# Will this change to a Trainium2 kernel pass its check?

The kernel runs 3 model parts in a row (whispe, codegen350, persimmon) on the 8 cores of one Trainium2 chip. It is written with Tile and Bass and kept as a source tree under src/, which a build step joins into one file. The check builds it, runs it in the instruction-level simulator with the race detector on, and compares the outputs with a reference. The source before the change passes.

## The change

~~~diff
--- a/src/whispe/norm_a.py
+++ b/src/whispe/norm_a.py
@@ -4,7 +4,7 @@
 from src.whispe.config import TILES
 PER = BLOCK // P
 BANKS = ((4, 5), (6, 7))
-ON_ACT = (1, 3)
+ON_ACT = (1, 3, 5)
 FIRST, NEXT = 3.3, 0.85
 def load(kit):
     x = kit.ins["whispe_x"]
~~~

## Review

The change adds index 5 to ON_ACT in src/whispe/norm_a.py, next to PER, BANKS, FIRST and NEXT. The question: where does that file use ON_ACT, and which tiles, banks and engines hang on it?

~~~text
$ cat -n src/whispe/norm_a.py | sed -n '1,80p'
1	from src.common.dims import ACTF, ALU, BF16, BLOCK, KT, P, WIDTH
2	from src.common.norms import Norm, halves
3	from src.common.planner import ACT, DVE, PE, POOL, Op, act, dve
4	from src.whispe.config import TILES
5	PER = BLOCK // P
6	BANKS = ((4, 5), (6, 7))
7	ON_ACT = (1, 3)
8	FIRST, NEXT = 3.3, 0.85
9	def load(kit):
10	    x = kit.ins["whispe_x"]
11	    kit.live.x = [kit.sb("whispe.x") for _ in range(TILES)]
12	    for t, tile in enumerate(kit.live.x):
13	        kit.stream.fetch(tile, [(tile[:], x[t * P : (t + 1) * P, :])], kit.nc.sync)
14	    kit.live.h = kit.sb("whispe.h")
15	class Tile:
16	    def __init__(self, kit, t, block):
17	        self.kit, self.t, self.block, self.x = kit, t, block, kit.live.x[t]
18	        self.norm, self.n = Norm(kit, "whispe.ln", 0, P), kit.sb("whispe.n")
19	    def flip(self):
20	        t = self.t % PER
21	        for k in range(KT):
22	            out = self.block.banks()[k // 4][:, k % 4, t * P : (t + 1) * P]
23	            self.kit.nc.tensor.transpose(out, self.n[:, k * P : (k + 1) * P], self.kit.consts.eye)
24	    def ops(self):
25	        norm, x, n, at, rank = self.norm, self.x[:], self.n[:], FIRST + NEXT * self.t, self.t
26	        if self.t in ON_ACT:
27	            a = Op(ACT, act(WIDTH), lambda: norm.total(x, n), [], rank, ready=at)
28	            b = Op(POOL, 0.2, lambda: norm.center_sum(WIDTH), [a], rank)
29	            c = Op(ACT, act(WIDTH), lambda: norm.squares(x, n), [b], rank)
30	            d = Op(POOL, 0.3, lambda: norm.spread(WIDTH), [c], rank)
31	            out, last, center = [a, b, c, d], d, Op(ACT, act(WIDTH), lambda: norm.center_act(n, x), [], rank)
32	        else:
33	            last = Op(DVE, 1.55, lambda: norm.stats(halves(x)), [], rank, ready=at)
34	            out, center = [last], Op(DVE, 0.5, lambda: norm.center(n, x), [], rank)
35	        root = Op(POOL, 0.75, norm.root, [last], rank)
36	        center.after = [root]
37	        self.root = root
38	        self.flipped = Op(PE, 0.9, self.flip, [center], rank)
39	        return out + [root, center, self.flipped]
40	class Block:
41	    def __init__(self, kit, j):
42	        self.kit, self.j, self.ps = kit, j, None
43	        self.tiles = [Tile(kit, t, self) for t in range(PER * j, PER * (j + 1))]
44	    def banks(self):
45	        if not self.ps:
46	            self.ps = [self.kit.ps("whispe.turn", [b], (P, 4, BLOCK), dtype=BF16) for b in BANKS[self.j % 2]]
47	        return self.ps
48	    def put(self, k):
49	        nc, out = self.kit.nc, self.kit.live.h[:, k, self.j * BLOCK : (self.j + 1) * BLOCK]
50	        src, g, b = self.ps[k // 4][:, k % 4, :], self.kit.vecs.col("whispe_g_a", k), self.kit.vecs.col("whispe_b_a", k)
51	        if k // 4:
52	            nc.vector.tensor_scalar(out, src, g, b, ALU.mult, ALU.add)
53	        else:
54	            nc.scalar.activation(out, src, ACTF.Identity, bias=b, scale=g)
55	    def ops(self, needs):
56	        out = [op for t in self.tiles for op in t.ops()]
57	        flips = [t.flipped for t in self.tiles]
58	        self.roots = [t.root for t in self.tiles]
59	        self.puts = [Op(DVE if k // 4 else ACT, dve(BLOCK) if k // 4 else act(BLOCK), lambda k=k: self.put(k), flips + needs, PER * self.j + 1) for k in range(KT)]
60	        return out + self.puts
~~~

Lines 26 to 34 show that a listed tile runs total, center_sum, squares, spread and center_act from ops labelled ACT and POOL, while another tile runs stats and center from ops labelled DVE. The question: what do these Norm methods in src/common/norms.py read, write and allocate, and on which engines?

~~~text
$ cat -n src/common/norms.py | sed -n '1,80p'
1	from src.common.dims import ACTF, ALU, COLS, EPS
2	def halves(x):
3	    return [x[:, c : c + COLS] for c in range(0, x.shape[1], COLS)]
4	class Norm:
5	    def __init__(self, kit, name, lo, hi):
6	        self.kit, self.lo, self.hi = kit, lo, hi
7	        self.raw, self.mv = kit.sb(name + ".raw"), kit.sb(name + ".mv")
8	        self.mean, self.var, self.eps, self.neg, self.rstd, self.shift = (self.mv[lo:hi, i : i + 1] for i in range(6))
9	    def stats(self, parts):
10	        for c, part in enumerate(parts):
11	            self.part(c, part)
12	        self.whole()
13	    def part(self, c, x):
14	        self.kit.nc.vector.bn_stats(self.raw[self.lo : self.hi, c, :], x)
15	    def whole(self):
16	        nc, rows = self.kit.nc, slice(self.lo, self.hi)
17	        nc.vector.bn_aggr(self.mv[rows, 0:2], self.raw[rows])
18	        nc.vector.tensor_scalar(self.eps, self.var, EPS, None, ALU.add)
19	    def total(self, x, junk):
20	        self.kit.nc.scalar.activation(junk, x, ACTF.Identity, accum_out=self.mean)
21	    def center_sum(self, n):
22	        self.kit.nc.gpsimd.tensor_scalar(self.neg, self.mean, -1.0 / n, None, ALU.mult)
23	    def squares(self, x, junk):
24	        self.kit.nc.scalar.activation(junk, x, ACTF.Square, bias=self.neg, accum_out=self.var)
25	    def spread(self, n):
26	        self.kit.nc.gpsimd.tensor_scalar(self.eps, self.var, 1.0 / n, EPS, ALU.mult, ALU.add)
27	        self.kit.nc.gpsimd.tensor_scalar(self.mean, self.neg, -1.0, None, ALU.mult)
28	    def root(self):
29	        nc = self.kit.nc
30	        nc.gpsimd.tensor_tensor(self.rstd, self.eps, self.kit.consts.power[self.lo : self.hi, :], ALU.pow)
31	        nc.gpsimd.tensor_scalar(self.shift, self.mean, self.rstd, -1.0, ALU.mult, ALU.mult)
32	    def center(self, out, x):
33	        self.kit.nc.vector.tensor_scalar(out, x, self.mean, self.rstd, ALU.subtract, ALU.mult)
34	    def center_act(self, out, x):
35	        self.kit.nc.scalar.activation(out, x, ACTF.Identity, bias=self.shift, scale=self.rstd)
~~~

In norms.py the scalar path writes n as junk in total and squares before center_act, reads mean, var, neg and shift from mv, and leaves raw unwritten. Hazards: slots of whispe.n, mv and raw, reuse of banks 4 to 7, engine order, deadlock with other work, and tile waits. The question: which lines of src name whispe tiles or norm_a?

~~~text
$ grep -rnE 'whispe\.(x|h|n|ln|turn)|norm_a|live\.x|live\.h\b' src
src/whispe/norm_a.py:11:    kit.live.x = [kit.sb("whispe.x") for _ in range(TILES)]
src/whispe/norm_a.py:12:    for t, tile in enumerate(kit.live.x):
src/whispe/norm_a.py:14:    kit.live.h = kit.sb("whispe.h")
src/whispe/norm_a.py:17:        self.kit, self.t, self.block, self.x = kit, t, block, kit.live.x[t]
src/whispe/norm_a.py:18:        self.norm, self.n = Norm(kit, "whispe.ln", 0, P), kit.sb("whispe.n")
src/whispe/norm_a.py:46:            self.ps = [self.kit.ps("whispe.turn", [b], (P, 4, BLOCK), dtype=BF16) for b in BANKS[self.j % 2]]
src/whispe/norm_a.py:49:        nc, out = self.kit.nc, self.kit.live.h[:, k, self.j * BLOCK : (self.j + 1) * BLOCK]
src/whispe/plan.py:8:    Buf("whispe.x", (P, WIDTH), BF16, BEGIN, BEGIN, TILES),
src/whispe/plan.py:9:    Buf("whispe.n", (P, WIDTH), BF16, BEGIN, BEGIN, 4),
src/whispe/plan.py:10:    Buf("whispe.ln.raw", (P, 2, 6), F32, BEGIN, BEGIN, TILES),
src/whispe/plan.py:11:    Buf("whispe.ln.mv", (P, 6), F32, BEGIN, BEGIN, TILES),
src/whispe/plan.py:12:    Buf("whispe.h", (P, KT, TOKENS), BF16, BEGIN, BEGIN),
src/whispe/plan.py:16:    Buf("whispe.neg", (P, 2), BF16, BEGIN, BEGIN, 6),
src/whispe/plan.py:23:    Buf("whispe.xo", (ROWS + 1, WIDTH), BF16, BEGIN, OUT),
src/whispe/plan.py:24:    Buf("whispe.hi", (ROWS + 1, WIDTH), BF16, BEGIN, FFN),
src/whispe/plan.py:26:    Buf("whispe.lnm.raw", (ROWS, 2, 6), F32, OUT, OUT),
src/whispe/plan.py:27:    Buf("whispe.lnm.mv", (ROWS, 6), F32, OUT, OUT),
src/whispe/plan.py:28:    Buf("whispe.n2", (ROWS, WIDTH), BF16, OUT, OUT),
src/whispe/plan.py:29:    Buf("whispe.h2", (P, KT, ROWS), BF16, OUT, FFN),
src/whispe/plan.py:30:    Buf("whispe.hid", (P, 4, ROWS), BF16, FFN, FFN, 3),
src/whispe/begin.py:4:from src.whispe import attend, norm_a, out_proj, qkv
src/whispe/begin.py:10:    norm_a.load(kit)
src/whispe/begin.py:26:        block = norm_a.Block(kit, j)
src/whispe/ffn.py:13:        self.hid = [kit.sb("whispe.hid") for _ in UP]
src/whispe/out_proj.py:9:    live.xo, live.hi, live.lo = kit.sb("whispe.xo"), kit.sb("whispe.hi"), kit.sb("whispe.lo")
src/whispe/out_proj.py:14:    for tile, at, name in ((live.xo, ROWS, "whispe_b_o"), (live.hi, ROWS, "whispe_b_down"), (live.y0, ROWS, "codegen350_b_down"), (live.y1, 2 * OWN, "persimmon_b_down")):
src/whispe/out_proj.py:20:    kit.nc.gpsimd.dma_start(out=kit.live.xo[t * HALF : (t + 1) * HALF, :], in_=rows)
src/whispe/out_proj.py:25:        rhs = live.xo[: ROWS + 1, n * COLS : (n + 1) * COLS]
src/whispe/out_proj.py:40:    norm, n2 = Norm(kit, "whispe.lnm", 0, ROWS), kit.sb("whispe.n2")
src/whispe/out_proj.py:46:    live.h2 = kit.sb("whispe.h2")
src/whispe/qkv.py:12:        nc, h, w = self.kit.nc, self.kit.live.h, self.kit.stream.get("whispe.qkv")
src/codegen350/flow.py:20:    live.h, live.hid, live.mix = kit.sb("codegen350.h"), kit.sb("codegen350.hid"), kit.sb("codegen350.mix")
src/codegen350/enter.py:40:        out = self.kit.live.h[:, k, self.j * BLOCK : (self.j + 1) * BLOCK]
src/codegen350/up.py:14:            rhs = kit.live.h[:, k, self.j * BLOCK : (self.j + 1) * BLOCK]
src/codegen350/qkv.py:20:            rhs = self.kit.live.h[:, k, self.span]
src/codegen350/qkv.py:56:            lhs = self.kit.live.h[:, k, first : first + P]
~~~

The grep gave four slots for whispe.n and TILES slots for whispe.x, whispe.ln.raw and whispe.ln.mv in src/whispe/plan.py. The new junk writes of tile 5 thus matter to slot reuse of whispe.n. The question: which lines of src define Op, act, dve, the engine labels ACT and POOL, and the functions that order or emit ops?

~~~text
$ grep -rnE 'class Op|def (act|dve|plan|emit|order|run|sb|ps)\b|^(ACT|DVE|PE|POOL)|planner|TILES =|BLOCK =|WIDTH =|COLS =|KT =' src
src/schedule.py:23:def run(tc, ins, outs):
src/common/kit.py:15:    def sb(self, name):
src/common/kit.py:17:    def ps(self, name, banks, shape, **kw):
src/common/arena.py:17:def plan(bufs, stages):
src/common/pipe.py:1:from src.common.planner import ACT, DVE, PE
src/common/pipe.py:22:    def run(self, engine, call, tiles, needs=(), mark=True):
src/common/dims.py:5:BLOCK = 256
src/common/dims.py:8:WIDTH = 1024
src/common/dims.py:9:KT = WIDTH // P
src/common/dims.py:11:COLS = 512
src/common/dims.py:16:ACTF = mybir.ActivationFunctionType
src/common/heads.py:3:from src.common.planner import ACT, DVE, NET, PE, TABLE, Op, act, dve, pe
src/common/planner.py:3:PE, ACT, DVE, POOL, SP, NET = "PE", "ACT", "DVE", "POOL", "SP", "NET"
src/common/planner.py:8:def act(n, count=1):
src/common/planner.py:10:def dve(n, count=1):
src/common/planner.py:15:class Op:
src/common/planner.py:26:def order(ops, pools):
src/common/planner.py:54:def emit(ops, pools):
src/whispe/config.py:6:TILES = TOKENS // P
src/whispe/norm_a.py:3:from src.common.planner import ACT, DVE, PE, POOL, Op, act, dve
src/whispe/norm_a.py:5:PER = BLOCK // P
src/whispe/finish.py:4:def run(kit):
src/whispe/begin.py:2:from src.common import planner, softmax
src/whispe/begin.py:3:from src.common.planner import PE, POOL, Op
src/whispe/begin.py:21:def run(kit, first, channel):
src/whispe/begin.py:39:    planner.emit(ops + attend.ops(kit, channel, queries, keys, values), attend.SHAPE.pools())
src/whispe/ffn.py:3:from src.common.planner import ACT, PE
src/whispe/ffn.py:6:PER = CHUNK // P
src/whispe/ffn.py:50:def run(kit):
src/whispe/out_proj.py:27:def run(kit, fill):
src/whispe/qkv.py:2:from src.common.planner import ACT, DVE, PE, Op, act, dve, pe
src/persimmon/down.py:3:from src.common.planner import ACT, DVE, PE
src/persimmon/down.py:7:def run(kit, i, channel):
src/persimmon/flow.py:9:def run(kit):
src/persimmon/merge.py:2:from src.common.planner import ACT, DVE, PE, Op, act
src/persimmon/enter.py:6:from src.common.planner import ACT, DVE, NET, PE, POOL, Op, act, dve, net, pe
src/persimmon/up.py:3:from src.common.planner import ACT, DVE, PE
src/persimmon/up.py:9:def run(kit):
src/persimmon/finish.py:4:BANKS, HALF_COLS = (0, 2), COLS // 2
src/persimmon/finish.py:13:def run(kit, i):
(54 lines in all)
~~~

The grep put order and emit in src/common/planner.py. The question: how does order place ops on the engines, and what does emit then issue?

~~~text
$ cat -n src/common/planner.py | sed -n '1,80p'
1	from collections import defaultdict
2	from dataclasses import dataclass, field
3	PE, ACT, DVE, POOL, SP, NET = "PE", "ACT", "DVE", "POOL", "SP", "NET"
4	HOP = 0.08
5	TABLE = 1.3
6	def pe(*columns):
7	    return sum(n / 1950 + 0.01 for n in columns)
8	def act(n, count=1):
9	    return count * (0.2 + n * 0.00083)
10	def dve(n, count=1):
11	    return count * (0.08 + n * 0.00104)
12	def net(megabytes):
13	    return 3.5 + 3 * megabytes
14	@dataclass(eq=False)
15	class Op:
16	    engine: str
17	    cost: float
18	    emit: object
19	    after: list = field(default_factory=list)
20	    rank: float = 0.0
21	    patience: float = 0.0
22	    pool: str = None
23	    frees: list = field(default_factory=list)
24	    ready: float = 0.0
25	    behind: list = field(default_factory=list)
26	def order(ops, pools):
27	    end, begun, busy, takes, freed_by = {}, {}, defaultdict(float), defaultdict(list), {}
28	    for op in ops:
29	        for taker in op.frees:
30	            freed_by[taker] = op
31	    left, out = list(ops), []
32	    def start(op):
33	        if any(a not in end for a in op.after + op.behind):
34	            return None
35	        at = max([busy[op.engine], op.ready] + [begun[a] + 0.01 for a in op.behind] + [end[a] + (HOP if a.engine != op.engine else 0.0) for a in op.after])
36	        if op.pool and len(takes[op.pool]) >= pools[op.pool]:
37	            last = freed_by[takes[op.pool][-pools[op.pool]]]
38	            if last not in end:
39	                return None
40	            at = max(at, end[last] + HOP)
41	        return at
42	    while left:
43	        starts = [(at + op.patience, op.rank, at, i) for i, op in enumerate(left) if (at := start(op)) is not None]
44	        assert starts, "the stage's work waits for itself"
45	        _, _, at, i = min(starts)
46	        op = left.pop(i)
47	        begun[op], end[op] = at, at + op.cost
48	        busy[op.engine] = end[op]
49	        if op.pool:
50	            takes[op.pool].append(op)
51	        out.append((at, op))
52	    out.sort(key=lambda x: x[0])
53	    return out, max(end.values())
54	def emit(ops, pools):
55	    ordered, length = order(ops, pools)
56	    for _, op in ordered:
57	        op.emit()
58	    print("PLAN", len(ops), round(length, 2))
59	    return length
~~~

Lines 26 to 59 of planner.py sort by simulated start and emit in that order; slots of whispe.n are not among the terms of that start. Tile 5's total could then be emitted before tile 1's flip. The question: does src/common/arena.py, whose plan the earlier grep listed, reuse slots by rotation, and does it place the tile at the moment of the call or at first use?

~~~text
$ cat -n src/common/arena.py | sed -n '1,80p'
1	from dataclasses import dataclass
2	from math import prod
3	from src.common.dims import BANK, BF16, F32
4	LIMIT = 207 * 1024
5	@dataclass(frozen=True)
6	class Buf:
7	    name: str
8	    shape: tuple
9	    dtype: object
10	    first: str
11	    last: str
12	    count: int = 1
13	    @property
14	    def bytes(self):
15	        size = prod(self.shape[1:]) * (2 if self.dtype is BF16 else 4)
16	        return -(-size // 32) * 32
17	def plan(bufs, stages):
18	    at = {s: i for i, s in enumerate(stages)}
19	    slots = [(b, i) for b in bufs for i in range(b.count)]
20	    slots.sort(key=lambda x: (-(at[x[0].last] - at[x[0].first] + 1) * x[0].bytes, x[0].name, x[1]))
21	    placed, out = [], {}
22	    for b, i in slots:
23	        lo, hi = at[b.first], at[b.last]
24	        assert lo <= hi, b
25	        taken = sorted((o, o + n) for o, n, l, h in placed if l <= hi and lo <= h)
26	        off = 0
27	        for s, e in taken:
28	            if off + b.bytes <= s:
29	                break
30	            off = max(off, e)
31	        placed.append((off, b.bytes, lo, hi))
32	        out[b.name, i] = off
33	    top = max(o + n for o, n, _, _ in placed)
34	    assert top <= LIMIT, f"the plan needs {top} bytes per partition"
35	    return out
36	class Arena:
37	    def __init__(self, tc, bufs, stages):
38	        self.bufs = {b.name: b for b in bufs}
39	        assert len(self.bufs) == len(bufs)
40	        self.offsets = plan(bufs, stages)
41	        self.at = {s: i for i, s in enumerate(stages)}
42	        self.now = 0
43	        self.turn = {}
44	        self.tc = tc
45	    def open(self, stack):
46	        self.sbuf = stack.enter_context(self.tc.sbuf_pool(name="arena", bufs=1))
47	        self.psum = stack.enter_context(self.tc.psum_pool(name="banks", bufs=1))
48	        return self
49	    def stage(self, name):
50	        assert self.at[name] >= self.now
51	        self.now = self.at[name]
52	    def take(self, name):
53	        b = self.bufs[name]
54	        assert self.at[b.first] <= self.now <= self.at[b.last], f"{name} is not planned for stage {self.now}"
55	        n = self.turn[name] = self.turn.get(name, -1) + 1
56	        return self.sbuf.tile(list(b.shape), b.dtype, name=f"{name}_{n}".replace(".", "_"), offset=self.offsets[name, n % b.count])
57	    def bank(self, name, index, shape, dtype=F32):
58	        n = self.turn[name] = self.turn.get(name, -1) + 1
59	        return self.psum.tile(list(shape), dtype, name=f"{name}_{n}".replace(".", "_"), offset=index * BANK)
60	    def turn_of(self, name, banks, shape, dtype=F32):
61	        n = self.turn.get(name, -1) + 1
62	        return self.bank(name, banks[n % len(banks)], shape, dtype)
~~~

In arena.py line 55 counts n up and line 56 makes a tile at the call, at the fixed offset of slot n modulo count, so with four slots whispe.n_4 and whispe.n_0 share an offset, and n_5 shares with n_1. The question: when does src/whispe/begin.py construct the blocks, and which ops stand beside them?

~~~text
$ cat -n src/whispe/begin.py | sed -n '1,60p'
1	from src.codegen350 import angles
2	from src.common import planner, softmax
3	from src.common.planner import PE, POOL, Op
4	from src.whispe import attend, norm_a, out_proj, qkv
5	from src.whispe.config import BLOCKS, TILES
6	AHEAD = 11
7	def loads(kit, rest):
8	    nc = kit.nc
9	    out_proj.begin(kit)
10	    norm_a.load(kit)
11	    kit.stream.pump(1)
12	    b_v = kit.live.b_v = kit.sb("whispe.b_v")
13	    kit.stream.fetch(b_v, [(b_v[:], kit.ins["whispe_b_v"][:].partition_broadcast(128))], nc.sync)
14	    kit.stream.pump(2)
15	    kit.consts.load(kit, "early")
16	    rest.load(nc.sync)
17	    angles.load(kit, nc.sync)
18	    kit.stream.pump(2)
19	    out_proj.load(kit)
20	    kit.stream.pump(AHEAD - 4)
21	def run(kit, first, channel):
22	    softmax.operands(kit, "whispe", kit.nc.vector.memset)
23	    ops = [Op(PE, 0.4, lambda: first.turn(0), ready=5.0, rank=1.5)]
24	    queries, keys, values = [], [], []
25	    for j in range(BLOCKS):
26	        block = norm_a.Block(kit, j)
27	        ops += block.ops(ops[:1])
28	        mine, q, k, v = qkv.block(kit, j, block.puts)
29	        ops += mine
30	        queries.append(q)
31	        keys += k
32	        values += v
33	        roots = block.roots
34	    ones = Op(POOL, 1.6, lambda: softmax.ones(kit, kit.nc.gpsimd.memset), list(roots), 25)
35	    ops.append(ones)
36	    for t in range(TILES):
37	        ops.append(Op(POOL, 1.1 if t else 6.0, lambda t=t: out_proj.own_rows(kit, t), [ones], 30))
38	    keys.append(ones)
39	    planner.emit(ops + attend.ops(kit, channel, queries, keys, values), attend.SHAPE.pools())
~~~

begin.py builds every block before line 39 emits. The slot question also turns on the number of tiles. The question: which value do TOKENS, P, CHUNK and TILES take in src, and does TILES exceed index 5?

~~~text
$ grep -rnE '^(TOKENS|P|TILES|CHUNK|BANK|P, .*)\b.*=' src
src/common/dims.py:2:P = 128
src/common/dims.py:12:BANK = 2048
src/whispe/config.py:3:TOKENS = 768
src/whispe/config.py:6:TILES = TOKENS // P
src/whispe/config.py:8:CHUNK = 512
src/persimmon/merge.py:4:BANK = 5
src/codegen350/config.py:3:TOKENS = 512
src/codegen350/config.py:6:TILES = TOKENS // P
~~~

TOKENS 768 over P 128 gives six tiles, so index 5 exists, and n_5 is thus created at n_1's offset before either is written. The question: which lines in docs outside the chip pages explain how a tile at a chosen offset displaces another tile?

~~~text
$ grep -rnE '(tile|pool)[^|]{0,60}`?offset=|evict|displac|bufs=1[^|]{0,80}offset|at (an|the same) offset|first write waits' docs
(library or docs, not printed)
~~~

The docs grep pointed to docs/trainium-docs/programming-models/02-tile.md lines 48 to 61, where the first write of a tile placed by offset waits for the last use of tiles written before on its bytes. The question: which users does that wait cover?

~~~text
$ cat -n docs/trainium-docs/programming-models/02-tile.md | sed -n '44,72p'
(library or docs, not printed)
~~~

02-tile.md lines 48 to 64 show that the first write of n_5 waits for the last use of n_1 if n_1 was written earlier. So the emitted place of tile 5's total against the work on n_1 matters. The question: does src/schedule.py set a mode that lets Tile move instructions on an engine, or does it keep the emitted order?

~~~text
$ cat -n src/schedule.py | sed -n '1,60p'
1	from contextlib import ExitStack
2	from concourse import mybir
3	from src.codegen350 import config as config2, flow as flow2, plan as plan2
4	from src.common import consts, stream, vecs
5	from src.common.arena import Buf
6	from src.common.dims import BF16, CORES, F32, P, WIDTH
7	from src.common.kit import Kit
8	from src.persimmon import config as config3, flow as flow3, plan as plan3
9	from src.whispe import begin, config, flow, plan
10	ENGINES = {mybir.EngineType.SP, mybir.EngineType.PE, mybir.EngineType.Activation, mybir.EngineType.DVE, mybir.EngineType.Pool}
11	STAGES = plan.STAGES + plan2.STAGES + plan3.STAGES
12	FIRST, LAST = STAGES[0], STAGES[-1]
13	SHARED = [
14	    *consts.bufs({"early": (FIRST, plan.OUT), "late": (plan.FFN, plan2.ENTER)}, FIRST, LAST),
15	    *vecs.bufs("vecs1", FIRST, FIRST),
16	    *vecs.bufs("vecs2", FIRST, LAST),
17	    Buf("warm.act", (P, 1), F32, FIRST, LAST),
18	    Buf("y0", (config.ROWS + 1, WIDTH), BF16, FIRST, LAST),
19	    Buf("y0all", (config.ROWS, CORES, WIDTH), BF16, plan2.RUN, plan2.RUN),
20	    Buf("y1", (config2.ROWS + 1, config3.IN), BF16, FIRST, LAST),
21	    Buf("y1all", (config2.ROWS, CORES, WIDTH), BF16, plan3.UP, LAST),
22	]
23	def run(tc, ins, outs):
24	    with ExitStack() as stack:
25	        loads = config.loads(ins) + config2.loads(ins) + config3.loads(ins)
26	        bufs = SHARED + stream.bufs(loads, FIRST) + plan.BUFS + plan2.BUFS + plan3.BUFS
27	        kit = Kit(tc, ins, outs, bufs, STAGES, loads)
28	        kit.arena.open(stack)
29	        with tc.manual_schedule(engines=ENGINES):
30	            everything(kit)
31	def everything(kit):
32	    groups = [vecs.Vecs(kit, "vecs1", config.FIRST_COLUMNS), vecs.Vecs(kit, "vecs2", config.COLUMNS + config2.COLUMNS + config3.COLUMNS)]
33	    kit.vecs = vecs.Groups(groups)
34	    groups[0].load(kit.nc.scalar)
35	    kit.consts = consts.Consts(kit)
36	    begin.loads(kit, groups[1])
37	    flow.attention(kit, groups)
38	    flow.mlp(kit)
39	    flow2.run(kit)
40	    flow3.run(kit)
~~~

schedule.py line 29 wraps everything in manual_schedule with the five engines of ENGINES, Activation among them. The question: which lines of 02-tile.md say whether manual_schedule keeps program order on an engine, and what a wait on later work does?

~~~text
$ grep -rnE 'manual_schedule|Deadlock|program order' docs/trainium-docs/programming-models/02-tile.md
(library or docs, not printed)
~~~

Lines 184 and 206 of 02-tile.md say that inside the region listed engines keep the written order, and that needing a slot which only later work on that engine frees stops the build. Plan order puts tile 5's total first. The question for the check: does the build stop on tile 5's total waiting for n_1?

## Verdict

1. The change moves tile 5 from stats and center to total, squares and center_act on ACT. norms.py line 20 makes total write n as junk, so n_5 is first written by total.
2. plan.py line 9 gives whispe.n four slots; arena.py line 56 puts n_5 on n_1's bytes. planner.py does not model that slot.
3. Before: n_5 was first written by center, after stats and root. DVE worked through stats4 (7.05 to 8.60), center2 (to 9.10) and stats5 (to 10.65). POOL ran root4 from 10.13 to 10.88 and root5 to 11.63, so center5 could not start before 11.71. flip1 starts at 10.29, so it was emitted first.
4. Now on ACT: total1 4.15 to 5.20; total3 5.85 to 6.90, since root0 holds POOL until 5.68 and squares1 is ready only at 5.96; squares1 to 7.95; squares3 (rank 3 before 5) to 9.00.
5. spread1 runs 8.03 to 8.33, root1 to 9.08, so center_act1 can start at 9.16. total5, ready since 7.55, starts at 9.00 and is emitted first.
6. Puts need both flips, so they do not fill ACT; begin.py line 39 hands attention the queries and keys.
7. schedule.py line 29 fixes that order. total5 waits for flip1, the last use of n_1; flip1 needs center_act1, which stands behind total5: a cycle.
8. Tile 4 on n_0 is safe: flip0 starts at 7.13, center4 at 10.96, since root4 stands behind spread3 and root3 on POOL. Offsets and banks are unchanged. Open: whether Tile handles the rewrite of n_1 differently; a refusal for deadlock weighs most.

Forecast: deadlock.

## The check

~~~text
tile_stack_whispe_codegen350_persimmon.py: 47 modules, 1694 lines
E   concourse.bass_interp.DeadlockException: Deadlock detected!
E   Tile ring0_1_1015 (needed by I-4318, InstRemoteWaitInc from src/common/stream.py:27) is waiting for a slot of tag 'offset=90112 bytes=8192 bufs=1 align_bytes=32' of pool 'arena' (bufs=1); all of that tag's slots are held by ring0_0_152.
E   Tile whispe_n_5_324 (needed by I-387, InstActivation from src/common/norms.py:20) is waiting for a slot of tag 'offset=116736 bytes=2048 bufs=1 align_bytes=32' of pool 'arena' (bufs=1); all of that tag's slots are held by whispe_n_1_312.
E   If the tiles on a line above must be live at the same time, raise bufs= for their tag or give some of them another tag.
E   If tiles on the same bytes must be live at the same time, give one of them other bytes, for example with offset= or a larger ring window.
Core 0 deadlocked waiting for tile slot ring0_1_1015 (space=SB, bytes=1048576, tag=Some("offset=90112 bytes=8192 bufs=1 align_bytes=32_arena_95")) in I-4318
Core 0 deadlocked waiting for tile slot whispe_n_5_324 (space=SB, bytes=262144, tag=Some("offset=116736 bytes=2048 bufs=1 align_bytes=32_arena_95")) in I-387
(cores stuck: [0]; every core's waits and its program are in check.log)
1 failed
~~~

## Finding the cause

The message answers yes: whispe_n_5 at norms.py line 20 waits for the bytes held by whispe_n_1, a cycle of the scheduler at the build. Two more slots for whispe.n would remove the sharing. The question: which buffers does src/whispe/plan.py place in stage BEGIN, and how large are they?

~~~text
$ cat -n src/whispe/plan.py | sed -n '1,40p'
1	from src.common.arena import Buf
2	from src.common.dims import BF16, BLOCK, CORES, F32, KT, P, WIDTH
3	from src.common.heads import PITCH
4	from src.whispe.config import ROWS, TILES, TOKENS
5	STAGES = ["whispe.begin", "whispe.out", "whispe.ffn"]
6	BEGIN, OUT, FFN = STAGES
7	BUFS = [
8	    Buf("whispe.x", (P, WIDTH), BF16, BEGIN, BEGIN, TILES),
9	    Buf("whispe.n", (P, WIDTH), BF16, BEGIN, BEGIN, 4),
10	    Buf("whispe.ln.raw", (P, 2, 6), F32, BEGIN, BEGIN, TILES),
11	    Buf("whispe.ln.mv", (P, 6), F32, BEGIN, BEGIN, TILES),
12	    Buf("whispe.h", (P, KT, TOKENS), BF16, BEGIN, BEGIN),
13	    Buf("whispe.b_v", (P, P), BF16, BEGIN, BEGIN),
14	    *[Buf(f"whispe.{x}{h}", (P, TOKENS), BF16, BEGIN, BEGIN) for x in "qk" for h in range(2)],
15	    Buf("whispe.v", (P, TILES, 2, PITCH), BF16, BEGIN, BEGIN),
16	    Buf("whispe.neg", (P, 2), BF16, BEGIN, BEGIN, 6),
17	    Buf("whispe.max", (P, 2), F32, BEGIN, BEGIN, 12),
18	    Buf("whispe.p", (P, 2, BLOCK), BF16, BEGIN, BEGIN, 9),
19	    Buf("whispe.rec", (P, 4, 1), F32, BEGIN, BEGIN, 4),
20	    Buf("whispe.rows", (P, 2, P), BF16, BEGIN, BEGIN, 3),
21	    Buf("whispe.mixed", (ROWS, CORES, P), BF16, BEGIN, OUT),
22	    Buf("whispe.mix", (P, KT, ROWS), BF16, OUT, OUT),
23	    Buf("whispe.xo", (ROWS + 1, WIDTH), BF16, BEGIN, OUT),
24	    Buf("whispe.hi", (ROWS + 1, WIDTH), BF16, BEGIN, FFN),
25	    Buf("whispe.lo", (ROWS, WIDTH), BF16, BEGIN, FFN),
26	    Buf("whispe.lnm.raw", (ROWS, 2, 6), F32, OUT, OUT),
27	    Buf("whispe.lnm.mv", (ROWS, 6), F32, OUT, OUT),
28	    Buf("whispe.n2", (ROWS, WIDTH), BF16, OUT, OUT),
29	    Buf("whispe.h2", (P, KT, ROWS), BF16, OUT, FFN),
30	    Buf("whispe.hid", (P, 4, ROWS), BF16, FFN, FFN, 3),
31	]
~~~

plan.py lines 8 to 25, all but line 22, give the BEGIN buffers, with x at six slots of 2048 bytes and n at four; the message puts n_1 at offset 116736. The question: which Buf lines elsewhere in src also live in the first stage, so that two more slots of 2048 bytes can be set against the 211968 of arena.py line 4?

~~~text
$ grep -rnE 'Buf\(|STAGES = |FIRST, LAST|RING|WINDOW|window' src
src/schedule.py:11:STAGES = plan.STAGES + plan2.STAGES + plan3.STAGES
src/schedule.py:12:FIRST, LAST = STAGES[0], STAGES[-1]
src/schedule.py:14:    *consts.bufs({"early": (FIRST, plan.OUT), "late": (plan.FFN, plan2.ENTER)}, FIRST, LAST),
src/schedule.py:16:    *vecs.bufs("vecs2", FIRST, LAST),
src/schedule.py:17:    Buf("warm.act", (P, 1), F32, FIRST, LAST),
src/schedule.py:18:    Buf("y0", (config.ROWS + 1, WIDTH), BF16, FIRST, LAST),
src/schedule.py:19:    Buf("y0all", (config.ROWS, CORES, WIDTH), BF16, plan2.RUN, plan2.RUN),
src/schedule.py:20:    Buf("y1", (config2.ROWS + 1, config3.IN), BF16, FIRST, LAST),
src/schedule.py:21:    Buf("y1all", (config2.ROWS, CORES, WIDTH), BF16, plan3.UP, LAST),
src/common/vecs.py:4:    return [Buf(f"{group}.rows", (P, P), BF16, first, first), Buf(f"{group}.cols", (P, P), F32, first, last), Buf(f"{group}.cols16", (P, P), BF16, first, last)]
src/common/stream.py:19:    return [Buf(f"ring{s}", (P, SLOT), BF16, first, loads[s::SLOTS][-1].last) for s in range(SLOTS)]
src/common/consts.py:39:        out += [Buf(f"consts.{group}.raw", (P, _wide(group) + 1), F32, load, cast), Buf(f"consts.{group}", (P, _wide(group)), BF16, load, last)]
src/common/consts.py:40:    out += [Buf("eye", (P, P), BF16, first, last), Buf("ones", (P, COLS), BF16, first, last)]
src/common/consts.py:41:    return out + [Buf("rest", (P, 1), F32, spans["late"][1], last), Buf("power", (P, 1), F32, first, last)]
src/whispe/plan.py:5:STAGES = ["whispe.begin", "whispe.out", "whispe.ffn"]
src/whispe/plan.py:8:    Buf("whispe.x", (P, WIDTH), BF16, BEGIN, BEGIN, TILES),
src/whispe/plan.py:9:    Buf("whispe.n", (P, WIDTH), BF16, BEGIN, BEGIN, 4),
src/whispe/plan.py:10:    Buf("whispe.ln.raw", (P, 2, 6), F32, BEGIN, BEGIN, TILES),
src/whispe/plan.py:11:    Buf("whispe.ln.mv", (P, 6), F32, BEGIN, BEGIN, TILES),
src/whispe/plan.py:12:    Buf("whispe.h", (P, KT, TOKENS), BF16, BEGIN, BEGIN),
src/whispe/plan.py:13:    Buf("whispe.b_v", (P, P), BF16, BEGIN, BEGIN),
src/whispe/plan.py:14:    *[Buf(f"whispe.{x}{h}", (P, TOKENS), BF16, BEGIN, BEGIN) for x in "qk" for h in range(2)],
src/whispe/plan.py:15:    Buf("whispe.v", (P, TILES, 2, PITCH), BF16, BEGIN, BEGIN),
src/whispe/plan.py:16:    Buf("whispe.neg", (P, 2), BF16, BEGIN, BEGIN, 6),
src/whispe/plan.py:17:    Buf("whispe.max", (P, 2), F32, BEGIN, BEGIN, 12),
src/whispe/plan.py:18:    Buf("whispe.p", (P, 2, BLOCK), BF16, BEGIN, BEGIN, 9),
src/whispe/plan.py:19:    Buf("whispe.rec", (P, 4, 1), F32, BEGIN, BEGIN, 4),
src/whispe/plan.py:20:    Buf("whispe.rows", (P, 2, P), BF16, BEGIN, BEGIN, 3),
src/whispe/plan.py:21:    Buf("whispe.mixed", (ROWS, CORES, P), BF16, BEGIN, OUT),
src/whispe/plan.py:22:    Buf("whispe.mix", (P, KT, ROWS), BF16, OUT, OUT),
src/whispe/plan.py:23:    Buf("whispe.xo", (ROWS + 1, WIDTH), BF16, BEGIN, OUT),
src/whispe/plan.py:24:    Buf("whispe.hi", (ROWS + 1, WIDTH), BF16, BEGIN, FFN),
src/whispe/plan.py:25:    Buf("whispe.lo", (ROWS, WIDTH), BF16, BEGIN, FFN),
src/whispe/plan.py:26:    Buf("whispe.lnm.raw", (ROWS, 2, 6), F32, OUT, OUT),
src/whispe/plan.py:27:    Buf("whispe.lnm.mv", (ROWS, 6), F32, OUT, OUT),
src/whispe/plan.py:28:    Buf("whispe.n2", (ROWS, WIDTH), BF16, OUT, OUT),
src/whispe/plan.py:29:    Buf("whispe.h2", (P, KT, ROWS), BF16, OUT, FFN),
src/whispe/plan.py:30:    Buf("whispe.hid", (P, 4, ROWS), BF16, FFN, FFN, 3),
src/persimmon/flow.py:2:from src.codegen350.flow_dims import FIRST, LAST
src/persimmon/plan.py:4:STAGES = ["persimmon.up", "persimmon.down"]
(88 lines in all)
~~~

The grep shows the BEGIN buffers of whispe and the shared rings, but not every size, so the total against 211968 stays open and arena.py line 34 will decide it. The question: with one slot of whispe.n for each tile, does the plan fit and does the build find an order?

The message names whispe_n_5, needed by the activation of norms.py line 20, waiting for bytes held by whispe_n_1. plan.py line 9 gives whispe.n four slots, so n_5 lies on n_1's bytes (arena.py line 56). The change at norm_a.py line 7 makes total write n_5 as junk on ACT, long before center would have. By planner.py costs and ready times, squares of tile 3 ends at 9.00, while center_act of tile 1 can start only at 9.16, after root1; so total of tile 5 is emitted first, and manual_schedule (schedule.py line 29) fixes that order. It waits for flip1, the last use of n_1, and flip1 needs the center_act behind it on ACT. The ring0_1 line is likely a consequence.

~~~diff
--- a/src/whispe/plan.py
+++ b/src/whispe/plan.py
@@ -6,7 +6,7 @@
 BEGIN, OUT, FFN = STAGES
 BUFS = [
     Buf("whispe.x", (P, WIDTH), BF16, BEGIN, BEGIN, TILES),
-    Buf("whispe.n", (P, WIDTH), BF16, BEGIN, BEGIN, 4),
+    Buf("whispe.n", (P, WIDTH), BF16, BEGIN, BEGIN, TILES),
     Buf("whispe.ln.raw", (P, 2, 6), F32, BEGIN, BEGIN, TILES),
     Buf("whispe.ln.mv", (P, 6), F32, BEGIN, BEGIN, TILES),
     Buf("whispe.h", (P, KT, TOKENS), BF16, BEGIN, BEGIN),
~~~

The check should pass: n_5 no longer shares bytes with n_1, so total of tile 5 waits for no flip and the cycle is gone, with the ring0_1 wait likely going too. The main risk is the plan's size, with 4096 more bytes in the first stage; it likely fits.

~~~text
tile_stack_whispe_codegen350_persimmon.py: 47 modules, 1694 lines
Relative error of output 0 in the simulator: 3.341e-03
Relative error of output 1 in the simulator: 4.815e-03
Relative error of output 2 in the simulator: 5.600e-03
1 passed
~~~

## Why

With index 5 in ON_ACT (src/whispe/norm_a.py line 7), total (src/common/norms.py line 20) first writes whispe_n_5, on ACT. Four slots (src/whispe/plan.py line 9) put it on whispe_n_1's bytes; the failed build names whispe_n_5 waiting for the slot held by whispe_n_1. By the planned costs, total of tile 5 starts at 9.00, ahead of center_act of tile 1 on ACT, possible from 9.16; flip of tile 1, which reads n_1, follows that center_act, so the wait closes a cycle. With TILES slots the check passed, which bears out the shared slot; no run printed the computed order or isolated the ring0_1 line.

With n_5 on n_1's bytes the check passed while center on DVE first wrote n_5 and failed once total on ACT did; with separate slots it passed.

Read before the verdict: src/whispe/norm_a.py:1-80, src/common/norms.py:1-80, src/common/planner.py:1-80, src/common/arena.py:1-80, src/whispe/begin.py:1-60, docs/trainium-docs/programming-models/02-tile.md:44-72, src/schedule.py:1-60.
